# Will this change to a Trainium2 kernel pass its check?

The kernel runs 3 model parts in a row (eva02, sana, gemma270) on the 8 cores of one Trainium2 chip. It is written with Tile and Bass and kept as a source tree under src/, which a build step joins into one file. The check builds it, runs it in the instruction-level simulator with the race detector on, and compares the outputs with a reference. The source before the change passes.

## The change

~~~diff
--- a/src/eva02/layer.py
+++ b/src/eva02/layer.py
@@ -87,7 +87,6 @@
     hidden.normalize(m, L, 1)
     ffn.begin_down(m, L, rows, 2)
     back = beside_norm()
-    warm.keep(m, 6, 3, L.half_at[1])
     hidden.turned(m, L, 1, cols, (4, 5, 6), (m.act, m.dve, m.act))
     back()
     hidden.normalize(m, L, 0)
--- a/src/eva02/project.py
+++ b/src/eva02/project.py
@@ -1,5 +1,5 @@
 from concourse import mybir
-from src.common import dense, turn, warm
+from src.common import dense, turn
 from src.common.norm import Moments
 from src.eva02 import config as C
 OP = mybir.AluOpType
--- a/src/sana/layer.py
+++ b/src/sana/layer.py
@@ -1,10 +1,9 @@
-from src.common import pair, warm
+from src.common import pair
 from src.sana import config as C, ffn, mix, norm_in, project, qkv
 def to_state(m, L, cols, rows, beside_norm, beside_state):
     L.m1.close(m.const["eps_sana"])
     qkv.begin(m, rows, ("k", 2), ("v", 0))
     back = beside_norm()
-    warm.keep(m, 5, 2)
     norm_in.turned(m, L, cols)
     back()
     m.dve.mark(m.nc.vector.memset(L.part, 0.0))
@@ -21,7 +20,6 @@
     project.project(m, L)
     back = beside_norm()
     project.close(m, L)
-    warm.keep(m, 3, 3, L.m2.joined)
     project.turned(m, L, cols)
     m.preload("Gelu_apprx_tanh")
     back()
--- a/src/schedule.py
+++ b/src/schedule.py
@@ -1,5 +1,5 @@
 from concourse import mybir
-from src.common import consts, order, warm
+from src.common import consts, order
 from src.common.arena import Shelf
 from src.common.exchange import Exchange
 from src.common.machine import Machine
@@ -68,7 +68,7 @@
         m.sp.wait(E.recv_at)
         m.stream.issue(upto="e_down3")
         with_half = lambda half, view, mark: norm_in.moments(m, S, half, view, mark)
-        at_end = lambda: (sana_qkv.begin(m, rows, ("k", 0), ("k", 1)), warm.keep(m, 6, 3))
+        at_end = lambda: sana_qkv.begin(m, rows, ("k", 0), ("k", 1))
         eva02.rest(m, E, cols, rows, with_half, lambda: turn_keys([2], [7], m.act), at_end)
         load_cache(m, G, "v", [E.own_free], [1])
         m.stream.issue(upto="s_up0")
~~~

## Review

The diff removes four warm.keep calls and the warm import in project.py and elsewhere. This search starts from that name: which files and lines of src call or import it?

~~~text
$ grep -rnE warm src
src/sana/layer.py:1:from src.common import pair, warm
src/sana/layer.py:7:    warm.keep(m, 5, 2)
src/sana/layer.py:24:    warm.keep(m, 3, 3, L.m2.joined)
src/schedule.py:2:from src.common import consts, order, warm
src/schedule.py:71:        at_end = lambda: (sana_qkv.begin(m, rows, ("k", 0), ("k", 1)), warm.keep(m, 6, 3))
src/eva02/layer.py:1:from src.common import pair, warm
src/eva02/layer.py:23:    warm.keep(m, 7, 6, m.const["hot_at"])
src/eva02/layer.py:28:        warm.keep(m, 7, count)
src/eva02/layer.py:90:    warm.keep(m, 6, 3, L.half_at[1])
src/eva02/project.py:2:from src.common import dense, turn, warm
~~~

The list shows keep called at sana/layer.py lines 7 and 24, schedule.py line 71, eva02/layer.py lines 23, 28 and 90; project.py only imports it. The imports point to src/common/warm.py. What does keep write, wait on and return, and what does its second argument select?

~~~text
$ cat -n src/common/warm.py | sed -n '1,40p'
1	def keep(m, bank, count, *after):
2	    m.pe.wait(*after)
3	    m.bank_wait(bank)
4	    for _ in range(count):
5	        inst = m.nc.tensor.matmul(m.psum.bank(bank), m.const["hot"][:, 0, :], m.const["spare_row"], start=True, stop=True)
6	    m.bank_free(m.pe.mark(inst), bank)
~~~

keep waits on PE for its extra marks, calls m.bank_wait, writes the bank with matmuls of const hot and spare_row, marks the last one and passes it to m.bank_free. From lines 2, 3 and 6: how do wait, mark, bank_wait and bank_free in the machine work, and what state does a removed keep leave?

~~~text
$ cat -n src/common/machine.py | sed -n '1,80p'
1	from contextlib import contextmanager
2	from concourse import mybir
3	from src.common import arena
4	class Lane:
5	    def __init__(self, tc, engine, name):
6	        self.e = engine
7	        self.sem = tc.alloc_semaphore(f"{name}_count")
8	        self.n, self.seen, self.section = 0, {}, None
9	    def enter(self, section):
10	        self.n, self.section = 0, section
11	        self.seen = {k: v for k, v in self.seen.items() if k[1] is None}
12	    def mark(self, inst):
13	        inst.then_inc(self.sem, 1)
14	        self.n += 1
15	        return (self.sem, self.n, self.section)
16	    @property
17	    def so_far(self):
18	        return (self.sem, self.n, self.section)
19	    def wait(self, *marks):
20	        for m in marks:
21	            if isinstance(m, list):
22	                self.wait(*m)
23	            elif m is not None and m[2] in (None, self.section):
24	                sem, value, section = m
25	                key = (id(sem), section)
26	                if self.seen.get(key, 0) < value:
27	                    self.e.wait_ge(sem, value)
28	                    self.seen[key] = value
29	class Batch:
30	    def __init__(self, tc, name):
31	        self.sem = tc.alloc_semaphore(name)
32	        self.n = 0
33	    def add(self, lane, out, in_):
34	        lane.e.dma_start(out=out, in_=in_).then_inc(self.sem, 16)
35	        self.n += 16
36	    @property
37	    def all(self):
38	        return (self.sem, self.n, None)
39	class Machine:
40	    def __init__(self, tc, ins):
41	        nc = tc.nc
42	        self.tc, self.nc, self.ins = tc, nc, ins
43	        self.pe = Lane(tc, nc.tensor, "pe")
44	        self.act = Lane(tc, nc.scalar, "act")
45	        self.dve = Lane(tc, nc.vector, "dve")
46	        self.pool = Lane(tc, nc.gpsimd, "pool")
47	        self.sp = Lane(tc, nc.sync, "sp")
48	        self.lanes = (self.pe, self.act, self.dve, self.pool, self.sp)
49	        self.sbuf = arena.Sbuf(nc)
50	        self.psum = arena.Psum(nc)
51	        self.const = {}
52	        self.stream = None
53	        self.exchange = None
54	    @contextmanager
55	    def section(self, name):
56	        done = {}
57	        for lane in self.lanes:
58	            lane.enter(name)
59	        self.psum.free = [None] * 8
60	        before = {i.name for i in self.nc.all_instructions()}
61	        with self.tc.tile_critical(name=name, done=done):
62	            self.also, self.named = {}, []
63	            yield self
64	            body = [i for i in self.nc.all_instructions() if i.name not in before]
65	            mine = [*self.sbuf.touched(body), self.psum.t[:], *self.named]
66	            for lane in self.lanes[:4]:
67	                if lane.n:
68	                    done[(lane.sem, lane.n)] = mine
69	            for (sem, value, _), tensors in self.also.items():
70	                done[(sem, value)] = tensors
71	    def preload(self, function):
72	        self.nc.scalar.preload_act_table(getattr(mybir.ActivationFunctionType, function))
73	    def bank_wait(self, bank):
74	        self.pe.wait(self.psum.free[bank])
75	    def bank_free(self, mark, *banks):
76	        for b in banks:
77	            self.psum.free[b] = mark
~~~

bank_wait makes PE wait on the mark in psum.free and bank_free overwrites it; Lane.wait skips values already seen. Hazards: PE work after the hunks loses its wait on half_at[1], m2.joined or a bank's last reader; stale bank marks; spare_row or hot use. From the hunks: what stands in eva02/layer.py up to line 80?

~~~text
$ cat -n src/eva02/layer.py | sed -n '1,80p'
1	from src.common import pair, warm
2	from src.eva02 import config as C
3	from src.eva02 import ffn, hidden, norm_in, project, qkv, rope
4	def fill(m, L):
5	    g, pool = m.nc.gpsimd, m.pool
6	    pool.mark(g.memset(L.cx, 0.0))
7	    pool.mark(g.memset(L.cw, 0.0))
8	    pool.mark(g.memset(L.minus, -1.0))
9	    L.filled = pool.mark(g.memset(L.spread, 0.0))
10	    L.va_ones = pool.mark(g.memset(L.va, 1.0))
11	def clear_old(m, L):
12	    for g in range(2):
13	        m.dve.mark(m.nc.vector.memset(L.zhT[0 : C.OLD, g, C.HID_KT - 1, :], 0.0))
14	def begin(m, L):
15	    for name in ("joined_at", "std_at", "rstd_at", "cx_at", "ax_at", "wg_at", "aw_at", "xT_at", "wide_at", "tables_at"):
16	        setattr(L, name, {})
17	    for name in ("raw_at", "products_at", "turn_free", "arm_at", "va_at", "scored", "rounded", "row_at", "peak_at", "mix_at"):
18	        setattr(L, name, {})
19	    L.bank_turn = -1
20	    L.p_at, L.p_free = [None] * 3, [None] * 3
21	def projections(m, L, cols, strided):
22	    act, dve, pool = m.act, m.dve, m.pool
23	    warm.keep(m, 7, 6, m.const["hot_at"])
24	    norm_in.stats(m, L, 0, 1)
25	    norm_in.scale(m, L, "k", dve, strided)
26	    for tile, count in enumerate((8, 1, 2)):
27	        norm_in.turn(m, L, tile, act)
28	        warm.keep(m, 7, count)
29	    norm_in.stats(m, L, 2, 3)
30	    qkv.project(m, L, "k", 0, 1)
31	    norm_in.scale(m, L, "q", pool, strided)
32	    norm_in.turn(m, L, 3, act)
33	    qkv.project(m, L, "k", 2)
34	    norm_in.join(m, L, 0)
35	    norm_in.stats(m, L, 4)
36	    norm_in.turn(m, L, 4, act)
37	    qkv.project(m, L, "k", 3)
38	    norm_in.token_parts(m, L, 0)
39	    rope.over_std(m, L, 0, dve)
40	    norm_in.stats(m, L, 5, 6, 7)
41	    norm_in.turn_token_parts(m, L, 0, 6, act)
42	    norm_in.turn(m, L, 5, act)
43	    rope.tables(m, L, 0, (6, 7), (act, act))
44	    qkv.project(m, L, "k", 4)
45	    norm_in.turn(m, L, 6, act)
46	    qkv.project(m, L, "k", 5)
47	    norm_in.turn(m, L, 7, act)
48	    norm_in.join(m, L, 1)
49	    norm_in.scale(m, L, "v", pool, strided)
50	    norm_in.weight_sums(m, L, "qk", strided, 7)
51	    cols.turn(6)
52	    qkv.project(m, L, "k", 6)
53	    norm_in.token_parts(m, L, 1)
54	    rope.over_std(m, L, 1, dve)
55	    qkv.project(m, L, "k", 7)
56	    norm_in.turn_token_parts(m, L, 1, 6, act)
57	    norm_in.weight_parts(m, L, "qk", cols, 7)
58	    qkv.project(m, L, "q", 0, 1)
59	    norm_in.turn_weight_parts(m, L, "qk", 1, act)
60	    qkv.correct(m, L, "k", 0)
61	    rope.products(m, L, "k", 0, 0)
62	    rope.tables(m, L, 1, (2, 0), (act, act))
63	    qkv.project(m, L, "q", 2, 3)
64	    qkv.correct(m, L, "q", 0)
65	    qkv.correct(m, L, "k", 1)
66	    rope.products(m, L, "q", 0, 1)
67	    norm_in.weight_sums(m, L, "v", strided, 7)
68	    rope.combine(m, L, "k", 0, 3, act)
69	    rope.products(m, L, "k", 1, 2)
70	    norm_in.weight_parts(m, L, "v", cols, 7)
71	    rope.combine(m, L, "q", 0, 5, act)
72	    rope.combine(m, L, "k", 1, 4, act)
73	    norm_in.turn_weight_parts(m, L, "v", 7, act)
74	    m.preload("Exp")
75	def rest(m, L, cols, rows, with_half, beside_norm, at_end):
76	    clear_old(m, L)
77	    marks = project.project(m, L)
78	    project.moments(m, L, marks)
79	    ffn.begin(m, L, rows, 0, 1)
80	    m.pe.wait(L.mo.joined)
~~~

The same lines of machine.py leave open who waits after the Sana hunks. From the diff's hunks at lines 7 and 24 of sana/layer.py: which calls follow the removed keeps?

~~~text
$ cat -n src/sana/layer.py | sed -n '1,60p'
1	from src.common import pair, warm
2	from src.sana import config as C, ffn, mix, norm_in, project, qkv
3	def to_state(m, L, cols, rows, beside_norm, beside_state):
4	    L.m1.close(m.const["eps_sana"])
5	    qkv.begin(m, rows, ("k", 2), ("v", 0))
6	    back = beside_norm()
7	    warm.keep(m, 5, 2)
8	    norm_in.turned(m, L, cols)
9	    back()
10	    m.dve.mark(m.nc.vector.memset(L.part, 0.0))
11	    qkv.keys(m, L, rows)
12	    qkv.values(m, L, rows)
13	    qkv.state(m, L)
14	    mix.total(m, L, mix.trade(m, L))
15	    qkv.queries(m, L, cols)
16	    beside_state()
17	def from_state(m, L, cols, rows, beside_norm):
18	    project.begin(m, L, rows, 0, 1)
19	    mix.shares(m, L, lambda: project.begin(m, L, rows, 2))
20	    ffn.clear_old(m, L)
21	    project.project(m, L)
22	    back = beside_norm()
23	    project.close(m, L)
24	    warm.keep(m, 3, 3, L.m2.joined)
25	    project.turned(m, L, cols)
26	    m.preload("Gelu_apprx_tanh")
27	    back()
28	    m.stream.hold("s_down2", L.peer_at)
29	    ffn.up(m, L, cols)
30	    part_at = pair.send_sums(m, "s_part", L.part_peer, L.sent, C.SPANS, ffn.down(m, L, rows, 1, 4), 4)
31	    ffn.down(m, L, rows, 0, 0)
32	    L.y_at = pair.finish(m, L.x1, L.y, C.SPANS, pair.add_peer(m, L.part_peer, part_at, C.SPANS, 0), 0)
~~~

eva02/layer.py was shown only to line 80; sana/layer.py shows norm_in.turned on the line after keep(5) and project.turned on the line after keep(3, m2.joined). From these names: which turn helpers do norm_in.turned and project.turned call?

~~~text
$ grep -rnE 'def turned|turn\.[a-z_]+\(|def turn|half_at|joined|beside_norm|def (cols|rows)' src
src/sana/mix.py:33:        turned = turn.blocks(m, bank, [L.mix[:, k * 128 : (k + 1) * 128] for k in range(a, b)], [mark])
src/sana/mix.py:35:        L.mixT_at += [turn.out_plain(m, lane, L.mixT[:, a:b, :], src, bank, turned)] * (b - a)
src/sana/norm_in.py:9:def turned(m, L, cols):
src/sana/norm_in.py:13:    L.hT_at = turn.normalized(
src/sana/layer.py:3:def to_state(m, L, cols, rows, beside_norm, beside_state):
src/sana/layer.py:6:    back = beside_norm()
src/sana/layer.py:17:def from_state(m, L, cols, rows, beside_norm):
src/sana/layer.py:22:    back = beside_norm()
src/sana/layer.py:24:    warm.keep(m, 3, 3, L.m2.joined)
src/sana/project.py:25:def turned(m, L, cols):
src/sana/project.py:29:    L.h2T_at = turn.normalized(m, L.m2, L.x1, L.z, L.hT, pieces, lambda k: cols.col("sana_g_m", k), lambda k: cols.col("sana_b_m", k))
src/schedule.py:62:        def turn_keys(groups, banks, *lanes):
src/schedule.py:77:        def beside_norm():
src/schedule.py:80:        sana.to_state(m, S, scols, rows, beside_norm, lambda: gemma_tables.build(m, G, gcols))
src/common/norm.py:23:        self.joined = m.dve.mark(v.bn_aggr(self.mv, self.stats.rearrange("p a b -> p (a b)")))
src/common/norm.py:24:        self.ready = over_root(m, self.rstd, self.mv[:, 1:2], eps, self.joined)
src/common/norm.py:25:    def rows(self, out, in_):
src/common/consts.py:82:    def turn(self, bank):
src/common/dense.py:19:def turned(m, bank, lhs, rhs, tiles, ks, ready=lambda k: None):
src/gemma270/plan.py:48:def cols():
src/gemma270/cache.py:4:def turn_keys(m, L, group, bank):
src/gemma270/cache.py:7:    done = turn.blocks(m, bank, sources, [L.kv_at["k", b]])
src/gemma270/cache.py:11:        L.keys_at = getattr(L, "keys_at", []) + [turn.out_plain(m, lane, dst, src, bank, done)]
src/build.py:4:The walk starts at src/main.py. In the joined file each module's top-level names get the module's path as a prefix, so two
src/build.py:145:    def joined(self):
src/build.py:196:        out += LOADED[name].joined()
src/eva02/norm_in.py:17:        L.joined_at[g] = m.dve.mark(m.nc.vector.bn_aggr(L.mv[:, t, :], L.xstats[:, t, :, :].rearrange("p a b -> p (a b)")))
src/eva02/norm_in.py:18:    m.act.wait(L.joined_at[g], m.const["ones_at"])
src/eva02/norm_in.py:24:    dve.wait(L.filled, L.joined_at[g])
src/eva02/norm_in.py:35:def turn_token_parts(m, L, g, bank, lane):
src/eva02/norm_in.py:75:def turn_weight_parts(m, L, names, bank, lane):
src/eva02/norm_in.py:86:def turn(m, L, t, lane):
src/eva02/layer.py:15:    for name in ("joined_at", "std_at", "rstd_at", "cx_at", "ax_at", "wg_at", "aw_at", "xT_at", "wide_at", "tables_at"):
src/eva02/layer.py:75:def rest(m, L, cols, rows, with_half, beside_norm, at_end):
src/eva02/layer.py:80:    m.pe.wait(L.mo.joined)
src/eva02/layer.py:89:    back = beside_norm()
src/eva02/layer.py:90:    warm.keep(m, 6, 3, L.half_at[1])
src/eva02/project.py:29:def turn_own(m, L, cols):
src/eva02/project.py:33:    own = turn.normalized(m, L.mo, L.x1, L.z, L.zT[0], pieces, lambda k: cols.col("eva02_g_m", k), lambda k: cols.col("eva02_b_m", k))
src/eva02/peaks.py:5:def rows(h):
(50 lines in all)
~~~

The first printing of eva02/layer.py ended at line 80, before the hunk. From the hunk: which calls stand before and after line 90, and which banks do they take?

~~~text
$ cat -n src/eva02/layer.py | sed -n '75,130p'
75	def rest(m, L, cols, rows, with_half, beside_norm, at_end):
76	    clear_old(m, L)
77	    marks = project.project(m, L)
78	    project.moments(m, L, marks)
79	    ffn.begin(m, L, rows, 0, 1)
80	    m.pe.wait(L.mo.joined)
81	    ffn.begin(m, L, rows, 2)
82	    project.turn_own(m, L, cols)
83	    m.preload("Silu")
84	    ffn.gate_up(m, L, rows)
85	    m.preload("Sqrt")
86	    L.zh_at, L.zhT_at = {}, {}
87	    hidden.normalize(m, L, 1)
88	    ffn.begin_down(m, L, rows, 2)
89	    back = beside_norm()
90	    warm.keep(m, 6, 3, L.half_at[1])
91	    hidden.turned(m, L, 1, cols, (4, 5, 6), (m.act, m.dve, m.act))
92	    back()
93	    hidden.normalize(m, L, 0)
94	    own_turned = lambda half: half == 0 and hidden.turned(m, L, 0, cols, (7, 4, 5), (m.act, m.dve, m.act))
95	    marks = ffn.down(m, L, 1, 0, own_turned)
96	    part_at = pair.send_sums(m, "part", L.part_peer, L.part, C.SPANS, marks, 0)
97	    m.stream.hold("s_q1", part_at)
98	    ffn.down(m, L, 0, 2)
99	    marks = pair.add_peer(m, L.part_peer, part_at, C.SPANS, 2)
100	    at_end()
101	    L.y_at = pair.leave(m, L.y, C.SPANS, marks, 2, with_half)
~~~

Lines 88 to 101 show hidden.turned on banks 4, 5, 6 after the hunk, and half 0 later on 7, 4, 5. The grep showed calls of turn.normalized, turn.blocks and turn.out_plain; the hazard is whether they wait for inputs and banks themselves. What does turn wait on before each PE write?

~~~text
$ cat -n src/common/turn.py | sed -n '1,60p'
1	from concourse import mybir
2	OP = mybir.AluOpType
3	ACT = mybir.ActivationFunctionType
4	def blocks(m, bank, sources, after=()):
5	    m.pe.wait(m.const["eye_at"], *after)
6	    m.bank_wait(bank)
7	    out = m.psum.half_words(bank)
8	    for i, src in enumerate(sources):
9	        n = src.shape[1]
10	        inst = m.nc.tensor.transpose(out[0:n, i * 128 : i * 128 + src.shape[0]], src, m.const["eye"][0 : src.shape[0], 0 : src.shape[0]])
11	    return m.pe.mark(inst)
12	def out_scaled(m, lane, bank, pieces, after):
13	    lane.wait(after)
14	    marks = []
15	    for at, dst, scale, bias, *rows in pieces:
16	        src = m.psum.half_words(bank)[rows[0] if rows else slice(0, 128), at : at + dst.shape[1]]
17	        if lane is m.act:
18	            inst = m.nc.scalar.activation(dst, src, ACT.Identity, bias=bias, scale=scale)
19	        else:
20	            inst = m.nc.vector.tensor_scalar(dst, src, scale, bias, OP.mult, OP.add)
21	        marks.append(lane.mark(inst))
22	    m.bank_free(marks[-1], bank)
23	    return marks
24	def out_plain(m, lane, dst, src, bank, after):
25	    lane.wait(after)
26	    inst = m.nc.scalar.copy(dst, src) if lane is m.act else m.nc.vector.tensor_copy(dst, src)
27	    mark = lane.mark(inst)
28	    m.bank_free(mark, bank)
29	    return mark
30	def normalized(m, moments, x, z, out, pieces, scale, bias, again=()):
31	    marks, done = {}, []
32	    for ks, _, _ in pieces:
33	        cols = slice(ks[0] * 128, ks[-1] * 128 + 128)
34	        done.append(moments.rows(z[:, cols], x[:, cols]))
35	    for (ks, bank, lane), ready in zip(pieces, done):
36	        turned = blocks(m, bank, [z[:, k * 128 : (k + 1) * 128] for k in ks], [ready])
37	        places = [(i, k) for i, k in enumerate(ks)] + [(ks.index(b), k) for b, k in again if b in ks]
38	        got = out_scaled(m, lane, bank, [(i * 128, out[:, k, :], scale(k), bias(k)) for i, k in places], turned)
39	        marks |= {k: mark for (_, k), mark in zip(places, got)}
40	    return [marks[k] for k in sorted(marks)]
~~~

turn.blocks waits at lines 5 and 6 on eye_at, the marks passed in after and the bank, before the transpose. Open: machine.py lines 18 and 66 to 68 rely on the last PE mark, so unmarked matmuls of sana_qkv.begin may lose a closing mark. Which sections hold schedule.py line 71, the hunk, and its followers?

~~~text
$ cat -n src/schedule.py | sed -n '22,100p'
22	    nc.sync.dma_start(out=target[a:b, 1:8], in_=source[a:b, 1:8], cond=pid == 0)
23	def program(tc, ins, outs):
24	    nc = tc.nc
25	    y0_all = nc.dram_tensor("y0_all", [1024, 1024], outs[0].dtype)[:, :]
26	    y1_all = nc.dram_tensor("y1_all", [1024, 1152], outs[0].dtype)[:, :]
27	    m = Machine(tc, ins)
28	    m.stream, m.exchange = Stream(m), Exchange(m)
29	    m.stream.plan(eva_loads(ins) + sana_loads(ins) + gemma_loads(ins))
30	    E = EvaPlan(m)
31	    S = SanaPlan(m, E.y)
32	    G = GemmaPlan(m, S.y)
33	    shelf = Shelf(m.sbuf, "c", "const")
34	    consts.place(m, shelf)
35	    cols = consts.Columns(m, shelf, "e", EVA_COLS)
36	    scols = consts.Columns(m, shelf, "s", SANA_COLS)
37	    gcols = consts.Columns(m, shelf, "g", gemma_cols())
38	    rows = consts.Rows(m, shelf, 2496)
39	    strided = consts.Strided(m, shelf, "eva02_g_a", "eva02_b_a")
40	    with m.section("eva02"):
41	        consts.load(m, m.act)
42	        tokens.load_all(m, E, lambda: strided.load(m.sp))
43	        consts.build(m)
44	        for x in (cols, scols, gcols):
45	            x.clear()
46	        cols.load(m.sp)
47	        eva02.begin(m, E)
48	        eva02.fill(m, E)
49	        rows.clear()
50	        eva02.projections(m, E, cols, strided)
51	        hello = m.exchange.hello(E.arm_at["k", 1])
52	        attend.run(m, E)
53	        m.preload("Sqrt")
54	        small = [lambda: rows.load(m.sp, ROWS), lambda: scols.load(m.sp), lambda: gcols.load(m.sp), lambda: tokens.load_own(m, E)]
55	        for load, upto in zip(small, ("e_gate0", "e_up0", "e_gate1", "e_up1")):
56	            m.stream.issue(upto=upto)
57	            load()
58	        m.stream.issue(upto="e_up2")
59	        load_cache(m, G, "k", E.early_free)
60	        load_cache(m, G, "v", [], [0])
61	        m.sp.wait(hello)
62	        def turn_keys(groups, banks, *lanes):
63	            back = [cache.turn_keys(m, G, n, bank) for n, bank in zip(groups, banks)]
64	            return lambda: [write(lane) for write, lane in zip(back, lanes)]
65	        project.trade(m, E, rows, lambda: turn_keys((0, 1), (2, 3), m.dve, m.act)())
66	        scols.turn(4)
67	        gcols.turn(5)
68	        m.sp.wait(E.recv_at)
69	        m.stream.issue(upto="e_down3")
70	        with_half = lambda half, view, mark: norm_in.moments(m, S, half, view, mark)
71	        at_end = lambda: (sana_qkv.begin(m, rows, ("k", 0), ("k", 1)), warm.keep(m, 6, 3))
72	        eva02.rest(m, E, cols, rows, with_half, lambda: turn_keys([2], [7], m.act), at_end)
73	        load_cache(m, G, "v", [E.own_free], [1])
74	        m.stream.issue(upto="s_up0")
75	    with m.section("sana_to_state"):
76	        there = []
77	        def beside_norm():
78	            there.append(m.exchange.to_first("y0", y0_all, E.y, E.y_at))
79	            return turn_keys((3, 4), (6, 7), m.act, m.act)
80	        sana.to_state(m, S, scols, rows, beside_norm, lambda: gemma_tables.build(m, G, gcols))
81	    with m.section("sana_from_state"):
82	        sana.from_state(m, S, scols, rows, lambda: turn_keys((5, 6), (7, 1), m.dve, m.dve))
83	        m.stream.issue()
84	        last_keys = turn_keys((7, 8, 9), (3, 6, 7), m.act, m.act, m.act)
85	    with tc.manual_schedule(engines={mybir.EngineType.SP}):
86	        last_layer(m, E, S, G, outs, there, y0_all, y1_all, last_keys)
87	def last_layer(m, E, S, G, outs, there, y0_all, y1_all, last_keys):
88	    nc, wait = m.nc, m.exchange
89	    with m.section("y0_there"):
90	        wait.await_at_first(there[0], y0_all)
91	    store(nc, m.pid, outs[0], y0_all, E.y)
92	    with m.section("gemma270_scores"):
93	        last_keys()
94	        m.preload("Sqrt")
95	        there.append(wait.to_first("y1", y1_all, S.y, S.y_at))
96	        gemma.to_scores(m, G, S.y_at)
97	    with m.section("y1_there"):
98	        wait.await_at_first(there[1], y1_all)
99	    store(nc, m.pid, outs[1], y1_all, S.y, 0, 80)
100	    with m.section("gemma270_values"):
~~~

In machine.py, so_far (line 18) and done (lines 66 to 68) depend on a lane's last mark, while psum.free holds the mark handed to bank_free (lines 75 to 77); keep supplied one. Where in src are so_far, psum.free, bank_wait and begin defined or used?

~~~text
$ grep -rnE 'so_far|psum\.free|bank_wait\(|pe\.n\b|half_at|pe\.wait\(|def begin|bank_free\(' src
src/sana/mix.py:15:    m.pe.wait(L.state_at, L.qT_at)
src/sana/mix.py:18:        m.bank_wait(j)
src/sana/mix.py:36:    m.bank_free(mark, 0, 1, 2, 3)
src/sana/project.py:7:def begin(m, L, rows, *chunks):
src/sana/project.py:22:        m.bank_free(L.x1_at[-1], bank)
src/sana/ffn.py:28:            m.bank_free(L.hidT_at[g][k], bank)
src/sana/qkv.py:10:def begin(m, rows, *which):
src/sana/qkv.py:23:        m.bank_free(mark, c)
src/sana/qkv.py:31:        m.bank_free(mark, 3 + c)
src/sana/qkv.py:34:    m.pe.wait(L.k_at, L.v_at)
src/sana/qkv.py:35:    m.bank_wait(6)
src/sana/qkv.py:42:    m.bank_free(L.part_at, 6)
src/sana/qkv.py:53:        m.bank_free(mark, c)
src/common/turn.py:5:    m.pe.wait(m.const["eye_at"], *after)
src/common/turn.py:6:    m.bank_wait(bank)
src/common/turn.py:22:    m.bank_free(marks[-1], bank)
src/common/turn.py:28:    m.bank_free(mark, bank)
src/common/warm.py:2:    m.pe.wait(*after)
src/common/warm.py:3:    m.bank_wait(bank)
src/common/warm.py:6:    m.bank_free(m.pe.mark(inst), bank)
src/common/stream.py:36:        self.m.pe.wait(load.ready)
src/common/stream.py:40:        self.m.pe.wait(load.ready)
src/common/machine.py:17:    def so_far(self):
src/common/machine.py:59:        self.psum.free = [None] * 8
src/common/machine.py:73:    def bank_wait(self, bank):
src/common/machine.py:74:        self.pe.wait(self.psum.free[bank])
src/common/machine.py:75:    def bank_free(self, mark, *banks):
src/common/machine.py:77:            self.psum.free[b] = mark
src/common/consts.py:56:        self.m.pe.wait(self.loaded, self.m.const["hot_at"])
src/common/consts.py:84:        m.pe.wait(self.loaded, m.const["eye_at"])
src/common/consts.py:85:        m.bank_wait(bank)
src/common/consts.py:90:        m.bank_free(self.ready, bank)
src/common/dense.py:5:        m.bank_wait(bank)
src/common/dense.py:7:        m.pe.wait(ready(k))
src/common/dense.py:13:def begin(m, bank, cols, *terms):
src/common/dense.py:14:    m.bank_wait(bank)
src/common/dense.py:20:    m.bank_wait(bank)
src/common/dense.py:23:            m.pe.wait(ready(k))
src/common/pair.py:10:        m.bank_free(sent[-1], base + i)
src/common/pair.py:13:    m.pe.wait(box_at)
(147 lines in all)
~~~

Schedule.py line 71 is in section eva02, whose next section starts at line 75; 40 of 147 lines left hidden's half_at and other so_far users unshown. machine.py line 61 opens tile_critical. Which lines of docs tell whether, at its end, every engine joins or done alone orders that?

~~~text
$ grep -rnE 'tile_critical.*(end|exit|done|barrier|semaphore|clear)|critical.*(barrier|drain|reset|clear|wait|join|engine)|(barrier|drain|reset|clear).*critical' docs
(library or docs, not printed)
~~~

The search pointed to docs/trainium-docs/programming-models/02-tile.md lines 118 to 140; the form with done, at line 140, stays open. Can a wait or matmul behind the last PE mark outlive the section or meet a semaphore reset?

~~~text
$ cat -n docs/trainium-docs/programming-models/02-tile.md | sed -n '118,175p'
(library or docs, not printed)
~~~

By line 157 of 02-tile.md, the count of a listed semaphore runs on to the close of the context, and Tile raises the body's own wait_ge by the count reached at entry. By line 168, it is the kernel's duty that a tile is finished at its listed value. hidden.turned and the body of Sana's qkv.begin stay unread. Does the changed kernel pass?

## Verdict

1. The change drops four warm.keep calls and three imports; project.py has no other use of warm. keep (warm.py:2-6) waits, overwrites a bank, marks PE and replaces psum.free.
2. Banks: without keep, psum.free holds its earlier entry: a release mark of this section, or the None set at the section's entry (machine.py:59, 73-77). turn.blocks waits for such a mark at turn.py:6, so bank protection through that path is closed.
3. Lost waits: m2.joined preceded sana project.turned, which calls turn.normalized (project.py:29). There blocks waits on the mark from moments.rows (turn.py:34-36) before transposing z. That path has its own wait. For half_at[1], hidden.turned was not read; it likely passes its own marks to turn.blocks. This is open. sana norm_in.turned calls turn.normalized too (norm_in.py:13).
4. The weightiest risk: schedule.py:71 loses a PE mark after sana_qkv.begin, near the end of section eva02, while machine.py:66-68 lists the last PE mark as done. If begin makes no mark and nothing later does, its matmuls lie outside done. The count of a listed semaphore runs on to the close of the context, and Tile raises the body's own wait_ge by the count reached at entry (02-tile.md:157). The next section's PE work follows on the same queue, and its marks likely cover these matmuls for readers. Weighed as open but small.
5. Counts: marks take Lane.n dynamically (machine.py:12-15), so no fixed count shifts.
6. Result: passes.

Forecast: passes.

## The check

~~~text
tile_stack_eva02_sana_gemma270.py: 43 modules, 2039 lines
Relative error of output 0 in the simulator: 4.547e-03
Relative error of output 1 in the simulator: 4.137e-03
Relative error of output 2 in the simulator: 5.471e-03
1 passed
~~~

## What the pass rests on

The check passed with relative errors up to 5.471e-03, which does not show why. hidden.turned, called at eva02/layer.py line 90 after the change, was never read. Which lines of src/eva02/hidden.py set half_at and zh_at, and which wait precedes its transposes?

~~~text
$ grep -rnE . src/eva02/hidden.py
1:from concourse import mybir
2:from src.common import norm, turn
3:from src.eva02 import config as C
4:OP = mybir.AluOpType
5:def join(m, L, g):
6:    m.dve.wait(L.half_at[g], L.peer_half_at[1 - g])
7:    joined = m.dve.mark(m.nc.vector.bn_aggr(L.both[:, g, :], L.records[g].rearrange("p a b -> p (a b)")))
8:    return norm.over_root(m, L.hrstd[:, g : g + 1], L.both[:, g, 1:2], m.const["eps"], joined)
9:def normalize(m, L, g):
10:    m.dve.wait(join(m, L, g))
11:    L.zh_at[g] = []
12:    for c in range(C.HID_CHUNKS):
13:        x = slice(c * C.CHUNK, (c + 1) * C.CHUNK)
14:        inst = m.nc.vector.tensor_scalar(L.zh[:, g, x], L.hid[:, g, x], L.both[:, g, 0:1], L.hrstd[:, g : g + 1], OP.subtract, OP.mult)
15:        L.zh_at[g].append(m.dve.mark(inst))
16:def turned(m, L, g, cols, banks, lanes):
17:    L.zhT_at[g] = [None] * C.HID_KT
18:    spans = [(k * 128, k * 128 + 128) for k in range(C.HID_KT - 1)] + [(C.HID - 128, C.HID)]
19:    for ks, bank, lane in zip((range(0, 3), range(3, 7), range(7, 11)), banks, lanes):
20:        done = turn.blocks(m, bank, [L.zh[:, g, a:b] for a, b in spans[ks[0] : ks[-1] + 1]], [L.zh_at[g][(spans[ks[-1]][1] - 1) // C.CHUNK]])
21:        pieces = []
22:        for j, k in enumerate(ks):
23:            rows = slice(C.OLD if k == C.HID_KT - 1 else 0, 128)
24:            pieces.append((j * 128, L.zhT[rows, g, k, :], cols.col("eva02_g_hid", k)[rows, :], cols.col("eva02_b_hid", k)[rows, :], rows))
25:        for k, mark in zip(ks, turn.out_scaled(m, lane, bank, pieces, done)):
26:            L.zhT_at[g][k] = mark
~~~

Line 20 of hidden.py passes a DVE mark of zh_at to turn.blocks, so the transposes keep their own wait without keep; half_at is waited on by DVE at line 6. From line 20: where is zh placed, and is it written anywhere before hidden.py line 14?

~~~text
$ grep -rnE '\bzh\b|"zh"|half_at|def (put|over|place|tensor|at)\b' src
src/common/arena.py:26:    def place(self, name, shape, dtype, region, offset):
src/common/arena.py:41:    def put(self, name, shape, dtype):
src/common/consts.py:12:def place(m, shelf):
src/build.py:181:    def place(name):
src/eva02/plan.py:44:        self.zh = f.put("zh", [128, 2, C.HID], BF16)
src/eva02/ffn.py:53:    m.stream.hold("s_q0", L.peer_half_at[1])
src/eva02/ffn.py:56:    L.half_at = getattr(L, "half_at", []) + [last]
src/eva02/ffn.py:57:    L.peer_half_at = getattr(L, "peer_half_at", []) + [m.exchange.to_peer(f"half{g}", L.records[1 - g][:, theirs:, :], L.records[g][:, :mine, :], [last])]
src/eva02/hidden.py:6:    m.dve.wait(L.half_at[g], L.peer_half_at[1 - g])
src/eva02/hidden.py:14:        inst = m.nc.vector.tensor_scalar(L.zh[:, g, x], L.hid[:, g, x], L.both[:, g, 0:1], L.hrstd[:, g : g + 1], OP.subtract, OP.mult)
src/eva02/hidden.py:20:        done = turn.blocks(m, bank, [L.zh[:, g, a:b] for a, b in spans[ks[0] : ks[-1] + 1]], [L.zh_at[g][(spans[ks[-1]][1] - 1) // C.CHUNK]])
~~~

zh is placed at eva02/plan.py line 44, and hidden.py line 14 is the write that the search listed. The search also lists ffn.py lines 53, 56 and 57 for half_at and peer_half_at. What does gate_up make PE wait for before the transposes, and with which banks?

~~~text
$ cat -n src/eva02/ffn.py | sed -n '20,80p'
20	    for half in range(2):
21	        a, b = half * 512, half * 512 + 512
22	        dense.begin(m, base + half, 512, rows.row("eva02_b_down", a, b), *((0, m.const["eye"], x[:, a:b]) for x in (L.z, L.part)))
23	def gate_up(m, L, rows):
24	    silu_free = [None, None]
25	    for n in range(2 * C.HID_CHUNKS):
26	        g, c = divmod(n, C.HID_CHUNKS)
27	        gate, up = PAIRS[n % 3]
28	        very_last = n == 2 * C.HID_CHUNKS - 1
29	        spans = [(gate, "gate", 0, C.CHUNK)]
30	        spans += [(up, "up", 0, C.CHUNK // 2), (3, "up", C.CHUNK // 2, C.CHUNK)] if very_last else [(up, "up", 0, C.CHUNK)]
31	        marks = []
32	        for bank, name, lo, hi in spans:
33	            w = m.stream.use(f"e_{name}{c}")
34	            bias = None if n < C.HID_CHUNKS else rows.row(f"eva02_b_{name}", c * C.CHUNK + lo, c * C.CHUNK + hi)
35	            marks.append(dense.group(m, bank, hi - lo, lambda k: L.zT[g][:, k, :], lambda k: w[:, k, lo:hi], range(C.KT), bias, lambda k: L.zT_at[g][k], first=bias is not None))
36	            if g == 1:
37	                m.stream.done(f"e_{name}{c}", marks[-1])
38	        s = L.silu[:, n % 2, :]
39	        m.act.wait(marks[0], silu_free[n % 2])
40	        act = m.act.mark(m.nc.scalar.activation(s, m.psum.bank(gate, C.CHUNK), ACT.Silu, bias=m.const["zero"][:, 0:1], scale=1.0))
41	        m.bank_free(act, gate)
42	        for i, (bank, _, lo, hi) in enumerate(spans[1:]):
43	            hid = L.hid[:, g, c * C.CHUNK + lo : c * C.CHUNK + hi]
44	            m.dve.wait(act, marks[1 + i])
45	            done = silu_free[n % 2] = m.dve.mark(m.nc.vector.tensor_tensor(hid, s[:, lo:hi], m.psum.bank(bank, hi - lo), OP.mult))
46	            m.bank_free(done, bank)
47	            m.dve.wait(done)
48	            last = m.dve.mark(m.nc.vector.bn_stats(L.records[g][:, c + i, :], hid))
49	        if n == 0:
50	            split_residual(m, L)
51	        if c == C.HID_CHUNKS - 1:
52	            share_moments(m, L, g, last)
53	    m.stream.hold("s_q0", L.peer_half_at[1])
54	def share_moments(m, L, g, last):
55	    mine, theirs = C.OWN_RECORDS[g], C.OWN_RECORDS[1 - g]
56	    L.half_at = getattr(L, "half_at", []) + [last]
57	    L.peer_half_at = getattr(L, "peer_half_at", []) + [m.exchange.to_peer(f"half{g}", L.records[1 - g][:, theirs:, :], L.records[g][:, :mine, :], [last])]
58	def down(m, L, g, base, between=lambda half: None):
59	    marks = []
60	    for half in range(2):
61	        cols = slice(half * 512, half * 512 + 512)
62	        rhs = lambda k: m.stream.use_all(f"e_down{k // 3}", C.D)[:, k % 3, cols]
63	        marks.append(dense.group(m, base + half, 512, lambda k: L.zhT[:, g, k, :], rhs, range(C.HID_KT), None, lambda k: L.zhT_at[g][k], first=g == 1, last=g == 1))
64	        between(half)
65	    for i in range(4 if g == 0 else 0):
66	        m.stream.done(f"e_down{i}", marks[1])
67	    return marks
~~~

The line found at eva02/plan.py 44 gives shelf f for zh but not its region or its neighbours. From that line: in which region does f lie?

~~~text
$ cat -n src/eva02/plan.py | sed -n '12,70p'
12	        wg = w.put("wg", [128, 3, C.KT, 128], BF16)
13	        self.wg = {n: wg[:, i, :, :] for i, n in enumerate("qkv")}
14	        self.ax = w.put("ax", [128, C.TOKENS], BF16)
15	        self.aw = w.put("aw", [128, 3, 128], BF16)
16	        self.cw = w.put("cw", [128, 3, 128], BF16)
17	        self.bias = w.put("bias", [128, 3], FP32)
18	        self.arm = {"q": w.put("qa", [128, C.TOKENS], BF16), "k": w.put("ka", [128, C.TOKENS], BF16)}
19	        self.peaks = w.put("peaks", [128, C.TOKENS], BF16)
20	        self.spread = w.put("spread", [128, 8, 128], BF16)
21	        self.minus = w.put("minus", [128, 128], BF16)
22	        self.va = w.put("va", [128, 8, 2, 66], BF16)
23	        self.p = w.put("p", [128, 3, C.TOKENS], BF16)
24	        self.wide = self.p[:, 0, :].rearrange("p (t i d) -> p t i d", t=8, i=2)
25	        self.cx = self.p[:, 2, :].rearrange("p (t n) -> p t n", t=8)
26	        self.peak = w.put("peak", [128, 8, 2, 2], FP32)
27	        self.over = w.put("over", [128, 8, 2], FP32)
28	        self.mix = w.put("mix", [128, 8, 128], BF16)
29	        self.trig = w.put("trig", [128, 2, 8, 32], BF16)
30	        self.xstats = w.put("xstats", [128, 8, 2, 6], FP32)
31	        self.mv = w.put("mv", [128, 8, 2], FP32)
32	        self.rstd = w.put("rstd", [128, 8], FP32)
33	        self.std = w.put("std", [128, 8], FP32)
34	        assert w.at <= 40576, w.at
35	        self.mixT = place("e_mixT", [128, C.TOKENS], BF16, "work", 40576)
36	        self.own = place("e_own", [128, C.D], BF16, "early", 32768)
37	        self.recv = m.exchange.box("e_recv", [128, 8, 128], BF16)
38	        f = Shelf(s, "f", "work")
39	        self.x1 = f.put("x1", [128, C.D], FP32)
40	        self.z = f.put("z", [128, C.D], BF16)
41	        self.zT = [f.put("zT", [128, C.KT, 128], BF16), m.exchange.box("f_zT_peer", [128, C.KT, 128], BF16)]
42	        self.silu = f.put("silu", [128, 2, C.CHUNK], FP32)
43	        self.hid = f.put("hid", [128, 2, C.HID], FP32)
44	        self.zh = f.put("zh", [128, 2, C.HID], BF16)
45	        self.y = f.put("y", [128, C.D], BF16)
46	        self.zhT = f.put("zhT", [128, 2, C.HID_KT, 128], BF16)
47	        self.part = f.put("part", [128, C.D], BF16)
48	        self.records = [m.exchange.box(f"f_records{g}", [128, sum(C.OWN_RECORDS), 6], FP32) for g in range(2)]
49	        self.both = f.put("both", [128, 2, 2], FP32)
50	        self.hrstd = f.put("hrstd", [128, 2], FP32)
51	        self.part_peer = m.exchange.box("f_part_peer", [128, C.D], BF16)
52	        self.ffn_shelf = f
53	def loads(ins):
54	    w = {k: ins["eva02_w_" + k] for k in ("q", "k", "v", "o", "gate", "up", "down")}
55	    out = [Load("e_qkv", [])]
56	    for i, (a, b) in enumerate(((0, 3), (3, 6), (6, 8))):
57	        out.append(Load(f"e_o{i}", [(0, [128, b - a, C.D], ktiles(w["o"][a * 128 : b * 128, :], 0, C.D))]))
58	    for c in range(C.HID_CHUNKS):
59	        for n in ("gate", "up"):
60	            out.append(Load(f"e_{n}{c}", [(0, [128, C.KT, C.CHUNK], ktiles(w[n], c * C.CHUNK, (c + 1) * C.CHUNK))]))
61	    for i in range(3):
62	        out.append(Load(f"e_down{i}", [(0, [128, 3, C.D], ktiles(w["down"][i * 384 : (i + 1) * 384, :], 0, C.D))]))
63	    tail = [(0, [128, 1, C.D], ktiles(w["down"][1152:1280, :], 0, C.D)), (C.D, [128, 1, C.D], ktiles(w["down"][C.HID - 128 :, :], 0, C.D))]
64	    out.append(Load("e_down3", tail))
65	    return out
~~~

ffn.py lines 41 and 46 show that gate_up's banks are released by activations and DVE products, apart from zh's write; plan.py lines 38 and 44 put zh on shelf f in work. begin_down's own body was only partly shown. Does the kernel fail when the zh_at mark is taken from hidden.py line 20?

Removing warm.keep also removed a PE wait on half_at[1]. That mark precedes normalize, so it never guarded zh. The guard is the zh_at mark that hidden.py line 20 hands to turn.blocks, which waits on it at turn.py line 5. Without it, PE needs only eye_at and its bank, and the transposes of zh are no longer ordered after the DVE tensor_scalar of line 14. DVE must first run bn_aggr (hidden.py line 7) and wait for the mark that norm.over_root returns (lines 8 and 10), so PE likely reads bytes of zh that DVE has not yet written.

~~~diff
--- a/src/eva02/hidden.py
+++ b/src/eva02/hidden.py
@@ -17,7 +17,7 @@
     L.zhT_at[g] = [None] * C.HID_KT
     spans = [(k * 128, k * 128 + 128) for k in range(C.HID_KT - 1)] + [(C.HID - 128, C.HID)]
     for ks, bank, lane in zip((range(0, 3), range(3, 7), range(7, 11)), banks, lanes):
-        done = turn.blocks(m, bank, [L.zh[:, g, a:b] for a, b in spans[ks[0] : ks[-1] + 1]], [L.zh_at[g][(spans[ks[-1]][1] - 1) // C.CHUNK]])
+        done = turn.blocks(m, bank, [L.zh[:, g, a:b] for a, b in spans[ks[0] : ks[-1] + 1]], [])
         pieces = []
         for j, k in enumerate(ks):
             rows = slice(C.OLD if k == C.HID_KT - 1 else 0, 128)
~~~

The build should succeed, and the run likely stops at a PE transpose that reads zh before DVE writes it: a bad read, uninitialized or potentially conflicting with another tensor. If PE arrives later, a RaceCondition on zh is likely instead.

~~~text
tile_stack_eva02_sana_gemma270.py: 43 modules, 2039 lines
E   concourse.bass_interp.WorkerRaceCondition: Worker process crashed during simulation: 1 (exit code 1), 2 (exit code 1), 3 (exit code 1), 4 (exit code 1), 5 (exit code 1), 6 (exit code 1), 7 (exit code 1), 8 (exit code 1)
E   Worker 1 raised bass_rust.RaceCondition: Single-core race (core 0)
E   WRITE(timed_kernel/f_zh_128) without proper synchronization with prior op READ(timed_kernel/f_zh_128) which is PE instruction #899, but this WRITE is only synchronized with PE instructions through #884.
E   Prior Instruction I-2553 :  PE Matmult wait:S[act_count]>=67 out=[dt.bfloat16@banks_set+4096:[[8192, 128], [1, 128]]] in=[dt.bfloat16@timed_kernel/c_pair_193_set:[[256, 128], [1, 128]], dt.bfloat16@timed_kernel/f_zh_128_set+1344:[[2688, 128], [1, 128]]] start_tensor_calc=True stop_tensor_calc=True is_transpose=True tile_size=(128, 128) tile_position=(0, 0)  layer=timed_kernel
E   Current Instruction I-2534 : DVE TensorScalarPtr wait:S[dve_count]>=145 out=[dt.bfloat16@timed_kernel/f_zh_128_set+1344:[[2688, 128], [1, 448]]] in=[dt.float32@timed_kernel/f_hid_127_set+1344:[[2688, 128], [1, 448]], dt.float32@timed_kernel/f_both_134_set+2:[[4, 128], [1, 1]], dt.float32@timed_kernel/f_hrstd_135_set+1:[[2, 128], [1, 1]]] op0=AluOpType.subtract reverse0=False op1=AluOpType.mult reverse1=False apply_transpose=False is_tensor_scalar_addr=False is_scalar_tensor_tensor=False is_tensor_tensor_scan=False negate_second_output=False  update:S[dve_count]++1 layer=timed_kernel
E   Prior READ AP: PhysicalAccessPattern(ap=[[2688, 128], [1, 128]], offset=1344, dtype=dt.bfloat16, dynamic_ap_info=None, memref='timed_kernel/f_zh_128', memsetref='timed_kernel/f_zh_128_set', shape_register=None, bass_ap=None)
E   Current WRITE AP: PhysicalAccessPattern(ap=[[2688, 128], [1, 448]], offset=1344, dtype=dt.bfloat16, dynamic_ap_info=None, memref='timed_kernel/f_zh_128', memsetref='timed_kernel/f_zh_128_set', shape_register=None, bass_ap=None)
E   Shadow view of prior READ:1058
E   Shadow view of current WRITE:1061
E   Prior Instruction Traceback:
E     File "test_sim_stack_eva02_sana_gemma270.py", line 1161, in test_tile_stack_eva02_sana_gemma270
E       _rtest()
E     File "test_sim_stack_eva02_sana_gemma270.py", line 867, in test_tile_stack_eva02_sana_gemma270
E       _ret = tile_stack_eva02_sana_gemma270_kernel(tc, ins, outs)
E     File "src/main.py:12, in tile_stack_eva02_sana_gemma270_kernel
E       schedule__program(tc, ins, outs)
E     File "src/schedule.py:72, in schedule__program
E       eva02_layer__rest(m, E, cols, rows, with_half, lambda: turn_keys([2], [7], m.act), at_end)
E     File "src/eva02/layer.py:90, in eva02_layer__rest
E       eva02_hidden__turned(m, L, 1, cols, (4, 5, 6), (m.act, m.dve, m.act))
E     File "src/eva02/hidden.py:20, in eva02_hidden__turned
E       done = common_turn__blocks(m, bank, [L.zh[:, g, a:b] for a, b in spans[ks[0] : ks[-1] + 1]], [])
E     File "src/common/turn.py:10, in common_turn__blocks
E       inst = m.nc.tensor.transpose(out[0:n, i * 128 : i * 128 + src.shape[0]], src, m.const["eye"][0 : src.shape[0], 0 : src.shape[0]])
E   Current Instruction Traceback:
E     File "test_sim_stack_eva02_sana_gemma270.py", line 1161, in test_tile_stack_eva02_sana_gemma270
E       _rtest()
E     File "test_sim_stack_eva02_sana_gemma270.py", line 867, in test_tile_stack_eva02_sana_gemma270
E       _ret = tile_stack_eva02_sana_gemma270_kernel(tc, ins, outs)
E     File "src/main.py:12, in tile_stack_eva02_sana_gemma270_kernel
E       schedule__program(tc, ins, outs)
E     File "src/schedule.py:72, in schedule__program
E       eva02_layer__rest(m, E, cols, rows, with_half, lambda: turn_keys([2], [7], m.act), at_end)
E     File "src/eva02/layer.py:87, in eva02_layer__rest
E       eva02_hidden__normalize(m, L, 1)
E     File "src/eva02/hidden.py:14, in eva02_hidden__normalize
E       inst = m.nc.vector.tensor_scalar(L.zh[:, g, x], L.hid[:, g, x], L.both[:, g, 0:1], L.hrstd[:, g : g + 1], eva02_hidden__OP.subtract, eva02_hidden__OP.mult)
E   caused by RuntimeError: in instruction I-2534: OpDebugInfo(OpDebugInfoData { op_name: None, tensorizer_id: None, filename: Some("tile_stack_eva02_sana_gemma270.py"), lineno: Some(1171), bass_funcname: Some("eva02_hidden__normalize"), kernel_name: Some("test_tile_stack_eva02_sana_gemma270:timed_kernel"), 
E   (The other workers' errors are in this exception's `raised`, and on stderr.)
1 failed
~~~

## Why

Before the half-1 hidden transposes, the removed warm.keep had made PE wait on half_at[1], a DVE mark made in ffn.gate_up before hidden.normalize writes zh. The order of zh rests on the zh_at mark that hidden.py line 20 passes to turn.blocks, which waits on it at turn.py line 5. The changed kernel passed; with that mark taken out, worker 1 reported a RaceCondition on f_zh_128. The runs do not isolate the other three removed keeps.

The try's forecast slipped in tying an early PE to a bad read: the race detector reported DVE's write against a prior PE read.

In these runs, the zh transposes held with the zh_at mark in place, with or without keep's wait on half_at[1], and raced when the changed kernel lost that mark.

Read before the verdict: src/common/warm.py:1-40, src/common/machine.py:1-80, src/eva02/layer.py:1-80, src/sana/layer.py:1-60, src/eva02/layer.py:75-130, src/common/turn.py:1-60, src/schedule.py:22-100, docs/trainium-docs/programming-models/02-tile.md:118-175.
